# Will this change to a Trainium2 kernel pass its check?

The kernel runs 3 model parts in a row (gte, moonl, ernie) on the 8 cores of one Trainium2 chip. It is written with Tile and Bass and kept as a source tree under src/, which a build step joins into one file. The check builds it, runs it in the instruction-level simulator with the race detector on, and compares the outputs with a reference. The source before the change passes.

## The change

~~~diff
--- a/src/common/consts.py
+++ b/src/common/consts.py
@@ -1,11 +1,11 @@
 import numpy as np
 from src.common.arena import CONST, CONST_END, stack
 from src.common.isa import BF, F32, P
-from src.common.stream import load
 BIG = -float(2**100)
 ROWS = {"gte_g_a": (0, 6), "gte_b_a": (6, 6), "gte_g_m": (12, 6), "gte_b_m": (18, 6), "moonl_g_a": (24, 8), "moonl_g_m": (32, 8),
         "moonl_g_c": (40, 2), "ernie_g_a": (42, 8), "ernie_g_m": (50, 8)}
 NROWS = 58
+PARAMS = 13
 PLAN = stack(
     CONST, CONST_END,
     ("id_f", (P, P), F32), ("id", (P, P), BF), ("ones", (P, P), BF), ("mask_f", (P, P), F32), ("mask", (P, P), BF), ("swap_f", (P, P), F32),
@@ -32,11 +32,14 @@
         pair = "o (%s d) -> o x h d"
         nc.scalar.dma_start(row[:, 0:128].rearrange(pair % "x h", h=2, x=2), bias[:, 0:128].rearrange(pair % "h x", h=2, x=2)).then_inc(s.par_in, 16)
         nc.scalar.dma_start(row[:, 128:192], bias[:, 128:192]).then_inc(s.par_in, 16)
-def sp_loads(k):
-    c, ins = k.c, k.ins
-    out = [load(f"par{j % 3}", c.par_rows[row : row + n, :], ins[name][:].rearrange("(t p) -> t p", p=P)) for j, (name, (row, n)) in enumerate(ROWS.items())]
-    out += [load("ecs", c.ecs_rows[:, 64 * j : 64 * j + 64], ins[f"ernie_{n}"][:, :]) for j, n in enumerate(("cos", "sin"))]
-    return out + [load(n, getattr(c, n)[:], k.tables[n][:, :]) for n in ("mask_f", "swap_f")]
+def pool_loads(k):
+    c, ins, s = k.c, k.ins, k.s
+    moves = [(c.par_rows[row : row + n, :], ins[name][:].rearrange("(t p) -> t p", p=P)) for name, (row, n) in ROWS.items()]
+    moves += [(c.ecs_rows[:, 64 * j : 64 * j + 64], ins[f"ernie_{n}"][:, :]) for j, n in enumerate(("cos", "sin"))]
+    moves += [(getattr(c, n)[:], k.tables[n][:, :]) for n in ("mask_f", "swap_f")]
+    for dst, src in moves:
+        k.nc.gpsimd.dma_start(dst, src).then_inc(s.prm, 16)
+    assert len(moves) == PARAMS
 def pool(k):
     nc, c, s = k.nc, k.c, k.s
     nc.gpsimd.memset(c.zero[:], 0.0)
--- a/src/common/params.py
+++ b/src/common/params.py
@@ -1,9 +1,7 @@
-from src.common.consts import NROWS
-from src.common.stream import landed
+from src.common.consts import NROWS, PARAMS
 def pe(k):
     pe, c, s = k.nc.tensor, k.c, k.s
-    for j in range(3):
-        landed(k, pe, f"par{j}")
+    pe.wait_ge(s.prm, 16 * PARAMS)
     pe.wait_ge(s.dg, 8)
     pe.transpose(k.bank.bf(2, NROWS), c.par_rows[:], c.id[:NROWS, :NROWS]).then_inc(s.pcp, 1)
     pe.wait_ge(s.pcd, 1)
@@ -12,9 +10,8 @@
     last.then_inc(s.pcp, 1)
 def dve(k):
     dve, c, s = k.nc.vector, k.c, k.s
-    landed(k, dve, "ecs")
+    dve.wait_ge(s.prm, 16 * PARAMS)
     dve.tensor_copy(c.ecs_rep[:], c.ecs_rows[:].rearrange("p (j e) -> p j e", j=2).unsqueeze(3).to_broadcast([1, 2, 64, 2])).then_inc(s.pcd, 1)
-    landed(k, dve, "mask_f")
     dve.tensor_copy(c.mask[:], c.mask_f[:]).then_inc(s.pcd, 1)
     dve.wait_ge(s.pcp, 1)
     dve.tensor_copy(c.par[:], k.bank.bf(2, NROWS)).then_inc(s.pcd, 1)
--- a/src/common/sems.py
+++ b/src/common/sems.py
@@ -1,7 +1,7 @@
 from types import SimpleNamespace
 RING = 12
 NAMES = (
-    "boot", "par_in", "par", "cs4", "wh", "xp", "xt_d", "xt_a", "csp", "tab", "own", "ones", "pcp", "pcd",
+    "boot", "prm", "par_in", "par", "cs4", "wh", "xp", "xt_d", "xt_a", "csp", "tab", "own", "ones", "pcp", "pcd",
     "qk", "raw", "rp", "vp", "vv",
     "sm", "rd", "dg", "st", "p", "pv", "ls", "nm",
     "nz", "ns", "nc", "nq", "ng", "nl", "nr", "nt", "no",
--- a/src/gte/attn.py
+++ b/src/gte/attn.py
@@ -42,7 +42,6 @@
                            weights=lambda h, i: g.pT[:, h % 2, i, :], scale=SCALE, mx=g.mx, diag=g.diag, sums=sums, normal=normal)
 def pe(k, a):
     k.nc.tensor.wait_ge(k.s.rp, 30)
-    k.nc.tensor.wait_ge(k.s.own, 2)
     k.nc.tensor.wait_ge(k.s.vv, 3)
     k.nc.tensor.wait_ge(k.s.ones, 2)
     attention.pe(k, a)
--- a/src/gte/loads.py
+++ b/src/gte/loads.py
@@ -11,10 +11,11 @@
         out.append(load(f"w{n}", getattr(g, f"w{n}")[:], ins[f"gte_w_{n}"][:, :].rearrange("(p t) n -> p t n", p=128)))
     return out + [load("bv", g.bv[:], ins["gte_b_v"][:].partition_broadcast(128))]
 def own(k):
-    g, ins = k.g, k.ins
-    x = ins["gte_x"][:, :].rearrange("(j r) d -> r j d", r=8)[bass.ds(k.pid, 1)]
-    out = [load("xo", g.xo[0:64, :], x[:, 16:80, :].squeeze(0)), load("xo", g.xo[64:80, :], x[:, 0:16, :].squeeze(0))]
-    wo = ins["gte_w_o"][:, :].rearrange("(g x) d -> x g d", x=192)
+    g, x = k.g, k.ins["gte_x"][:, :].rearrange("(j r) d -> r j d", r=8)[bass.ds(k.pid, 1)]
+    return [load("xo", g.xo[0:64, :], x[:, 16:80, :].squeeze(0)), load("xo", g.xo[64:80, :], x[:, 0:16, :].squeeze(0))]
+def out_w(k):
+    g, wo = k.g, k.ins["gte_w_o"][:, :].rearrange("(g x) d -> x g d", x=192)
+    out = []
     for j in range(0, 4, 2):
         out += [load("gwo", g.woA[:, j : j + 2], wo[0:128, j : j + 2]), load("gwo", g.woB[64:128, j : j + 2], wo[128:192, j : j + 2])]
     return out
--- a/src/gte/turn.py
+++ b/src/gte/turn.py
@@ -39,7 +39,7 @@
 def pe_own(k):
     pe, g, s = k.nc.tensor, k.g, k.s
     landed(k, pe, "xo")
-    pe.wait_ge(s.vv, 3)
+    pe.wait_ge(s.dg, 8)
     for t in range(6):
         last = pe.transpose(k.bank.bf(3, 480)[:, 80 * t : 80 * t + 80], g.xo[:, t * 128 : t * 128 + 128], k.c.id[:80, :80])
     last.then_inc(s.own, 1)
--- a/src/schedule.py
+++ b/src/schedule.py
@@ -31,7 +31,7 @@
     land = [(k.g.land0, 12, 80), (k.m.land1, 16, 64)]
     clear = [stream.load("land", dst[:].rearrange("p r n -> p (r n)").rearrange("p (x n) -> p x n", n=512),
                          k.c.zero[:rows].unsqueeze(1).to_broadcast([rows, n, 512])) for dst, n, rows in land]
-    items = g_loads.gate_w(k) + m_loads.queries(k) + [gate(s.ones, 1)] + clear
+    items = g_loads.own(k) + m_loads.queries(k) + [gate(s.ones, 1)] + clear
     items += [gate(s.nm, 3)] + g_loads.up_w(k)
     items += [gate(s.no, 1)] + g_loads.down_w(k) + m_loads.latent(k) + m_loads.out_w(k)[:4]
     items += [gate(s.pt, 1), gate(s.up, 4)] + m_loads.out_w(k)[4:] + m_loads.gate_w(k)
@@ -42,13 +42,12 @@
     return items
 def sp(k):
     nc, s = k.nc, k.s
-    first = g_loads.inputs(k)
+    first = g_loads.inputs(k) + g_loads.out_w(k) + g_loads.gate_w(k)
     stream.issue(k, first, window=sems.RING)
     k.pid = nc.sync.partition_id()
-    small, rest = g_loads.own(k) + consts.sp_loads(k), loads(k)
-    k.at = stream.places(first + small + rest)
-    stream.issue(k, small, len(first), window=sems.RING)
-    stream.issue(k, rest, len(first + small))
+    rest = loads(k)
+    k.at = stream.places(first + rest)
+    stream.issue(k, rest, len(first))
     for arrived, n, done in ((s.l0, 2, s.done0), (s.l1, 4, s.done1)):
         nc.sync.wait_ge(s.rw, n)
         nc.sync.wait_ge(arrived, FIRST_GOT)
@@ -56,6 +55,7 @@
 def pool(k):
     nc, s = k.nc, k.s
     consts.pool(k)
+    consts.pool_loads(k)
     g_turn.pool(k)
     g_qkv.pool(k)
     g_attn.pool(k)
@@ -80,8 +80,8 @@
     k.pid_pe = k.nc.tensor.partition_id()
     g_turn.pe(k)
     g_qkv.pe(k)
+    g_attn.pe(k, k.ga)
     g_turn.pe_own(k)
-    g_attn.pe(k, k.ga)
     params.pe(k)
     g_oproj.pe(k)
     g_mlp.pe(k)
@@ -103,8 +103,8 @@
     k.nc.scalar.preload_act_table_set("natural_log_exp_and_others")
     g_turn.act(k)
     g_qkv.act(k)
+    attention.act(k, k.ga)
     g_turn.act_own(k)
-    attention.act(k, k.ga)
     g_oproj.act(k)
     g_mlp.act(k)
     m_inp.act(k)
~~~

## Review

The change moves small parameter loads to the gpsimd queue with a new semaphore prm and reorders own, gate_w and out_w loads. How does src/schedule.py order the engines and the loads today?

~~~text
$ cat -n src/schedule.py | sed -n '1,80p'
1	from types import SimpleNamespace
2	from src.common import arena, attention, consts, params, sems, stream
3	from src.common.exchange import FIRST_GOT, SENT
4	from src.ernie import attn as e_attn
5	from src.ernie import keys as e_keys
6	from src.ernie import loads as e_loads
7	from src.ernie import mlp as e_mlp
8	from src.ernie import oproj as e_oproj
9	from src.ernie import plan as e_plan
10	from src.ernie import qkv as e_qkv
11	from src.gte import attn as g_attn
12	from src.gte import loads as g_loads
13	from src.gte import mlp as g_mlp
14	from src.gte import oproj as g_oproj
15	from src.gte import plan as g_plan
16	from src.gte import qkv as g_qkv
17	from src.gte import rows as g_rows
18	from src.gte import turn as g_turn
19	from src.moonl import attn as m_attn
20	from src.moonl import inp as m_inp
21	from src.moonl import lift as m_lift
22	from src.moonl import loads as m_loads
23	from src.moonl import mlp as m_mlp
24	from src.moonl import oproj as m_oproj
25	from src.moonl import plan as m_plan
26	from src.moonl import proj as m_proj
27	from src.moonl import reorder as m_reorder
28	from src.moonl import rows as m_rows
29	def loads(k):
30	    s, gate = k.s, stream.gate
31	    land = [(k.g.land0, 12, 80), (k.m.land1, 16, 64)]
32	    clear = [stream.load("land", dst[:].rearrange("p r n -> p (r n)").rearrange("p (x n) -> p x n", n=512),
33	                         k.c.zero[:rows].unsqueeze(1).to_broadcast([rows, n, 512])) for dst, n, rows in land]
34	    items = g_loads.gate_w(k) + m_loads.queries(k) + [gate(s.ones, 1)] + clear
35	    items += [gate(s.nm, 3)] + g_loads.up_w(k)
36	    items += [gate(s.no, 1)] + g_loads.down_w(k) + m_loads.latent(k) + m_loads.out_w(k)[:4]
37	    items += [gate(s.pt, 1), gate(s.up, 4)] + m_loads.out_w(k)[4:] + m_loads.gate_w(k)
38	    items += [gate(s.rq, 6), gate(s.qx, 1)] + m_loads.up_w(k)[:5]
39	    items += [gate(s.nm, 5)] + m_loads.up_w(k)[5:]
40	    items += [gate(s.no, 5)] + m_loads.down_w(k) + e_loads.keys(k)
41	    items += [gate(s.pt, 2)] + e_loads.proj(k) + e_loads.values(k) + e_loads.out_w(k) + e_loads.mlp_w(k)
42	    return items
43	def sp(k):
44	    nc, s = k.nc, k.s
45	    first = g_loads.inputs(k)
46	    stream.issue(k, first, window=sems.RING)
47	    k.pid = nc.sync.partition_id()
48	    small, rest = g_loads.own(k) + consts.sp_loads(k), loads(k)
49	    k.at = stream.places(first + small + rest)
50	    stream.issue(k, small, len(first), window=sems.RING)
51	    stream.issue(k, rest, len(first + small))
52	    for arrived, n, done in ((s.l0, 2, s.done0), (s.l1, 4, s.done1)):
53	        nc.sync.wait_ge(s.rw, n)
54	        nc.sync.wait_ge(arrived, FIRST_GOT)
55	        nc.sync.nop().then_inc(done, 1)
56	def pool(k):
57	    nc, s = k.nc, k.s
58	    consts.pool(k)
59	    g_turn.pool(k)
60	    g_qkv.pool(k)
61	    g_attn.pool(k)
62	    g_oproj.pool(k)
63	    m_inp.pool(k)
64	    for t in range(8):
65	        m_reorder.pool(k, t)
66	    g_mlp.pool(k)
67	    stream.landed(k, nc.gpsimd, "land")
68	    m_proj.pool(k)
69	    m_lift.pool(k)
70	    g_rows.pool(k)
71	    e_mlp.clear(k)
72	    m_attn.pool(k)
73	    m_oproj.pool(k)
74	    m_mlp.pool(k)
75	    e_oproj.pool(k)
76	    m_rows.pool(k)
77	    e_mlp.pool(k)
78	    nc.gpsimd.wait_ge(s.sent, 18 * SENT)
79	def pe(k):
80	    k.pid_pe = k.nc.tensor.partition_id()
~~~

Nothing has been shown yet on the stream helpers. How do load, landed, issue and places in src/common/stream.py count and wait?

~~~text
$ cat -n src/common/stream.py | sed -n '1,80p'
1	from src.common.sems import RING
2	WINDOW = 4
3	def load(name, dst, src):
4	    return (name, dst, src)
5	def gate(sem, count):
6	    return (None, sem, count)
7	def places(items):
8	    at = {}
9	    for i, (name, _, _) in enumerate(x for x in items if x[0]):
10	        at.setdefault(name, []).append(i)
11	    return at
12	def issue(k, items, i=0, window=WINDOW):
13	    sp, ring = k.nc.sync, k.s.ring
14	    for name, a, b in items:
15	        if name is None:
16	            sp.wait_ge(a, b)
17	            continue
18	        for j in (i - RING, i - window):
19	            if j >= 0 and (j == i - window or window < RING):
20	                sp.wait_ge(ring[j % RING], 16 * (j // RING + 1))
21	        sp.dma_start(a, b).then_inc(ring[i % RING], 16)
22	        i += 1
23	def landed(k, engine, name):
24	    for i in k.at[name][-RING:]:
25	        engine.wait_ge(k.s.ring[i % RING], 16 * (i // RING + 1))
26	def rows(name, dst, src, tiles, step):
27	    view = src[:, :].rearrange("(t p) n -> p t n", p=128)
28	    return [load(name, dst[:, t : min(t + step, tiles)], view[:, t : min(t + step, tiles)]) for t in range(0, tiles, step)]
~~~

The stream code waits per ring slot, by index modulo 12, and issue waits for i-12 and i-window. Which banks, tiles and semaphores does src/gte/turn.py use in pe_own and act_own?

~~~text
$ cat -n src/gte/turn.py | sed -n '1,80p'
1	from src.common.isa import ALU, spread
2	from src.common.stream import landed
3	from src.gte.loads import ORDER
4	def pieces(tile):
5	    t = (128 * tile - 128) % 640
6	    out, row = [], 0
7	    while row < 128:
8	        n = min(128 - row, 320 - (t + row) % 320)
9	        out.append((row, n, (t + row) // 320, (t + row) % 320 // 8))
10	        row += n
11	    return out
12	def place(engine_copy, dst, src, tile):
13	    for row, n, half, j in pieces(tile):
14	        out = dst[:, :, 320 * half : 320 * half + 320].rearrange("p t (r j) -> p t r j", r=8)[..., j : j + n // 8]
15	        last = engine_copy(out, src[:, :, row : row + n].rearrange("p t (j r) -> p t r j", r=8))
16	    return last
17	def x_bank(k, n):
18	    return k.bank.bf(n % 2, 768).rearrange("p (t n) -> p t n", t=6)
19	def table_bank(k, j):
20	    return k.bank.bf(2 + j, 640)
21	def pe(k):
22	    pe, g, s = k.nc.tensor, k.g, k.s
23	    pe.wait_ge(s.boot, 17)
24	    for n, tile in enumerate(ORDER):
25	        landed(k, pe, f"x{tile}")
26	        if n >= 2:
27	            pe.wait_ge(s.xt_a if n % 2 else s.xt_d, n // 2)
28	        for t in range(6):
29	            last = pe.transpose(x_bank(k, n)[:, t, :], g.x[:, tile, t::6], k.c.id[:])
30	        last.then_inc(s.xp, 1)
31	    pe.wait_ge(s.par_in, 64)
32	    pe.transpose(k.bank.bf(4, 2), k.c.b_rows[:, 0:128], k.c.id[:2, :2])
33	    pe.transpose(k.bank.bf(4, 2, rows=(0, 64), at=2), k.c.b_rows[:, 128:192], k.c.id[:2, :2]).then_inc(s.csp, 1)
34	    pe.wait_ge(s.cs4, 3)
35	    for j in range(2):
36	        for tile in range(5):
37	            last = pe.transpose(table_bank(k, j)[:, 128 * tile : 128 * tile + 128], g.cs4[:, tile, j, :], k.c.id[:])
38	        last.then_inc(s.csp, 1)
39	def pe_own(k):
40	    pe, g, s = k.nc.tensor, k.g, k.s
41	    landed(k, pe, "xo")
42	    pe.wait_ge(s.vv, 3)
43	    for t in range(6):
44	        last = pe.transpose(k.bank.bf(3, 480)[:, 80 * t : 80 * t + 80], g.xo[:, t * 128 : t * 128 + 128], k.c.id[:80, :80])
45	    last.then_inc(s.own, 1)
46	def evacuate(k, engine_copy, engine, n, sem):
47	    engine.wait_ge(k.s.xp, n + 1)
48	    place(engine_copy, k.g.xT[:], x_bank(k, n), ORDER[n]).then_inc(sem, 1)
49	def table(k, engine_copy, engine, j, dst):
50	    engine.wait_ge(k.s.csp, j + 2)
51	    for tile in range(5):
52	        last = place(engine_copy, dst[:].unsqueeze(1), table_bank(k, j)[:, 128 * tile : 128 * tile + 128].unsqueeze(1), tile)
53	    last.then_inc(k.s.tab, 1)
54	def dve(k):
55	    nc, c, s = k.nc, k.c, k.s
56	    nc.vector.wait_ge(s.boot, 16)
57	    nc.vector.tensor_copy(c.id[:], c.id_f[:]).then_inc(s.boot, 1)
58	    for j in range(2):
59	        for q in range(4):
60	            nc.vector.memset(c.pick[32 * q : 32 * q + 32, j : j + 1], float(q % 2 == j))
61	    for n in (0, 2):
62	        evacuate(k, nc.vector.tensor_copy, nc.vector, n, s.xt_d)
63	    nc.vector.wait_ge(s.csp, 1)
64	    nc.vector.tensor_copy(c.qkb[:, 0:2], k.bank.bf(4, 2))
65	    nc.vector.tensor_copy(c.qkb[0:64, 2:4], k.bank.bf(4, 2, rows=(0, 64), at=2)).then_inc(s.par, 1)
66	    evacuate(k, nc.vector.tensor_copy, nc.vector, 4, s.xt_d)
67	    table(k, nc.vector.tensor_copy, nc.vector, 0, k.g.cosT)
68	def act(k):
69	    nc, s = k.nc, k.s
70	    for n in (1, 3):
71	        evacuate(k, nc.scalar.copy, nc.scalar, n, s.xt_a)
72	    table(k, nc.scalar.copy, nc.scalar, 1, k.g.sinT)
73	def act_own(k):
74	    k.nc.scalar.wait_ge(k.s.own, 1)
75	    k.nc.scalar.copy(k.g.xoT[:].rearrange("p t n -> p (t n)"), k.bank.bf(3, 480)).then_inc(k.s.own, 1)
76	def pool(k):
77	    nc, g, s = k.nc, k.g, k.s
78	    rows = lambda j: g.cs4[:, :, j].rearrange("p t (h d) -> p t h d", h=4)
79	    landed(k, nc.gpsimd, "cos")
80	    nc.gpsimd.tensor_copy(rows(0), spread(g.cs[:, 0], 2, 4)).then_inc(s.cs4, 1)
~~~

In src/schedule.py the old order runs own before attention. What does src/gte/attn.py do in each engine, and which counts does it wait for?

~~~text
$ cat -n src/gte/attn.py | sed -n '1,80p'
1	from types import SimpleNamespace
2	from src.common import attention, exchange
3	from src.gte.config import SCALE, TILES
4	DIAG = (((0, 0, 0, 128), (128, 1, 0, 128), (256, 2, 0, 64)), ((0, 2, 64, 64), (64, 3, 0, 128), (192, 4, 0, 128)), ((0, 5, 0, 128), (128, 6, 0, 128), (256, 7, 0, 64)))
5	def describe(k):
6	    nc, g = k.nc, k.g
7	    def queries(h):
8	        return g.qB[:] if h == 2 else g.qm[:, 320 * h : 320 * h + 320]
9	    def keys(h):
10	        return g.kB if h == 2 else g.kA
11	    def bank_m(n):
12	        return k.bank.f32(2 * (n % 2), 640, rows=(0, 64 if n == 7 else 128))
13	    def bank_t(h, i):
14	        return k.bank.f32(4 + (5 * h + i) % 2, 320)
15	    def scores(n):
16	        q = g.qm[:, 128 * n : 128 * n + 128] if n < 5 else g.qB[:, 128 * (n - 5) : min(320, 128 * (n - 4))]
17	        for cols in (slice(0, 512), slice(512, 640)):
18	            last = nc.tensor.matmul(bank_m(n)[:, cols], q, keys(n // 5 * 2)[:, cols], start=True, stop=True)
19	        return last
20	    def scores_t(h, i):
21	        st = bank_t(h, i)
22	        nc.tensor.matmul(st, keys(h)[:, 128 * i : 128 * i + 128], queries(h), start=True, stop=False)
23	        for j, (first, n, row, rows) in enumerate(DIAG[h]):
24	            on = slice(row, row + rows)
25	            last = nc.tensor.matmul(st[:, first : first + rows], k.c.ones[on, :], g.diag[on, n, on], start=False, stop=j == 2)
26	        return last
27	    def bank_v(h):
28	        return k.bank.f32(6 + h % 2, 320)
29	    def values(h, i):
30	        at = max(0, 128 * h - 64)
31	        return nc.tensor.matmul(bank_v(h), g.v[:, i, at : at + 128], g.pT[:, h % 2, i, :], start=i == 0, stop=i == 4)
32	    def sums(h):
33	        mix, ones = (slice(64, 128), slice(0, 64)) if h else (slice(0, 64), slice(64, 128))
34	        return bank_v(h)[ones, :], g.rc[mix, h % 2, :]
35	    def normal(h):
36	        mix = slice(64, 128) if h else slice(0, 64)
37	        out, mixed, recip = (g.mixB if h == 2 else g.mixA)[mix, :], bank_v(h)[mix, :], g.rc[mix, h % 2, :]
38	        if h != 1:
39	            return [(out, mixed, recip)]
40	        return [(out[:, 256:320], mixed[:, 0:64], recip[:, 0:64]), (out[:, 0:256], mixed[:, 64:320], recip[:, 64:320])]
41	    return SimpleNamespace(tiles=TILES, t=5, slots=2, m0=0, t0=0, h0=0, scores=scores, scores_t=scores_t, values=values, bank_m=bank_m, bank_t=bank_t,
42	                           weights=lambda h, i: g.pT[:, h % 2, i, :], scale=SCALE, mx=g.mx, diag=g.diag, sums=sums, normal=normal)
43	def pe(k, a):
44	    k.nc.tensor.wait_ge(k.s.rp, 30)
45	    k.nc.tensor.wait_ge(k.s.own, 2)
46	    k.nc.tensor.wait_ge(k.s.vv, 3)
47	    k.nc.tensor.wait_ge(k.s.ones, 2)
48	    attention.pe(k, a)
49	def pool(k):
50	    g, s = k.g, k.s
51	    pattern = "R p (S n) -> S p (R n)"
52	    k.nc.gpsimd.wait_ge(s.nm, 2)
53	    exchange.to_all(k, g.recvA[:], g.mixA[:], s.xa, "rearrange", pattern, n=40)
54	    k.nc.gpsimd.wait_ge(s.nm, 3)
55	    exchange.to_all(k, g.recvB[64:128, :], g.mixB[64:128, :], s.xb, "rearrange", pattern, n=40)
~~~

The order of the engines after line 80 of src/schedule.py is still unread. What follows the moved calls on pe and act?

~~~text
$ cat -n src/schedule.py | sed -n '79,158p'
79	def pe(k):
80	    k.pid_pe = k.nc.tensor.partition_id()
81	    g_turn.pe(k)
82	    g_qkv.pe(k)
83	    g_turn.pe_own(k)
84	    g_attn.pe(k, k.ga)
85	    params.pe(k)
86	    g_oproj.pe(k)
87	    g_mlp.pe(k)
88	    m_inp.pe(k)
89	    m_proj.pe(k)
90	    g_rows.pe(k)
91	    m_lift.pe(k)
92	    m_attn.pe(k, k.ma)
93	    m_oproj.pe(k)
94	    m_mlp.pe(k, lambda g: [e_keys.pe(k, n) for n in range(3 * g, 3 * g + 3)])
95	    e_qkv.pe(k)
96	    e_attn.pe(k)
97	    m_rows.pe(k)
98	    e_oproj.pe(k)
99	    e_mlp.pe(k)
100	    e_mlp.finish_pe(k)
101	def act(k):
102	    consts.act_loads(k)
103	    k.nc.scalar.preload_act_table_set("natural_log_exp_and_others")
104	    g_turn.act(k)
105	    g_qkv.act(k)
106	    g_turn.act_own(k)
107	    attention.act(k, k.ga)
108	    g_oproj.act(k)
109	    g_mlp.act(k)
110	    m_inp.act(k)
111	    m_proj.act(k)
112	    m_lift.act(k)
113	    attention.act(k, k.ma)
114	    m_oproj.act(k)
115	    m_mlp.act(k, lambda g: [e_keys.take(k, n) for n in range(3 * g, 3 * g + 3) if n % 2])
116	    e_qkv.act(k)
117	    e_attn.act(k)
118	    e_oproj.act(k)
119	    e_mlp.act(k)
120	def dve(k):
121	    k.pid_dve = k.nc.vector.partition_id()
122	    g_turn.dve(k)
123	    g_qkv.dve(k)
124	    attention.dve(k, k.ga)
125	    params.dve(k)
126	    g_oproj.dve(k)
127	    g_mlp.dve(k, lambda g: [m_reorder.dve(k, t) for t in (2 * g, 2 * g + 1)])
128	    m_inp.dve(k)
129	    m_proj.dve(k)
130	    g_rows.dve(k)
131	    m_lift.dve(k)
132	    attention.dve(k, k.ma)
133	    m_oproj.dve(k)
134	    m_mlp.dve(k, lambda g: [e_keys.take(k, n) for n in range(3 * g, 3 * g + 3) if n % 2 == 0])
135	    e_qkv.dve(k)
136	    e_attn.dve(k)
137	    m_rows.dve(k)
138	    e_oproj.dve(k)
139	    e_mlp.dve(k)
140	    e_mlp.finish_dve(k)
141	def run(tc, ins, outs):
142	    nc = tc.nc
143	    k = SimpleNamespace(tc=tc, nc=nc, ins=ins, outs=outs, s=sems.make(tc), bank=arena.Banks(nc), tables=consts.tables(nc))
144	    k.c, k.g, k.m, k.e = (arena.place(nc, p) for p in (consts.PLAN, g_plan.PLAN, m_plan.PLAN, e_plan.PLAN))
145	    k.ga, k.ma = g_attn.describe(k), m_attn.describe(k)
146	    with tc.tile_critical(name="layers"):
147	        for program in (sp, pool, pe, act, dve):
148	            program(k)
149	    out = outs[0][:, :].rearrange("(j r) d -> j r d", r=8)
150	    nc.sync.dma_start(out[16:80], k.g.land0[0:64])
151	    nc.sync.dma_start(out[0:16], k.g.land0[64:80])
152	    nc.sync.dma_start(outs[1][:, :].rearrange("(i r) d -> i r d", r=8), k.m.land1[:])
153	    nc.sync.dma_start(outs[2][:, :], k.e.erows[:])
~~~

The stream code showed no reader of the small loads. What does src/common/consts.py place, load and compute, and in which order on the pool engine?

~~~text
$ cat -n src/common/consts.py | sed -n '1,80p'
1	import numpy as np
2	from src.common.arena import CONST, CONST_END, stack
3	from src.common.isa import BF, F32, P
4	from src.common.stream import load
5	BIG = -float(2**100)
6	ROWS = {"gte_g_a": (0, 6), "gte_b_a": (6, 6), "gte_g_m": (12, 6), "gte_b_m": (18, 6), "moonl_g_a": (24, 8), "moonl_g_m": (32, 8),
7	        "moonl_g_c": (40, 2), "ernie_g_a": (42, 8), "ernie_g_m": (50, 8)}
8	NROWS = 58
9	PLAN = stack(
10	    CONST, CONST_END,
11	    ("id_f", (P, P), F32), ("id", (P, P), BF), ("ones", (P, P), BF), ("mask_f", (P, P), F32), ("mask", (P, P), BF), ("swap_f", (P, P), F32),
12	    ("b_rows", (2, 192), BF), ("qkb", (P, 4), F32), ("pick", (P, 2), F32), ("par_rows", (NROWS, P), BF), ("par", (P, NROWS), F32), ("ecs_rows", (1, 128), BF), ("ecs_rep", (1, 2, 64, 2), BF), ("ecs", (P, 2), F32), ("eps", (P, 2), F32), ("zero", (P, 512), BF),
13	)
14	def tables(nc):
15	    r, i = np.divmod(np.arange(P), 16)
16	    token = 8 * i + r
17	    mask = np.where(token[:, None] >= token[None, :], 0.0, BIG).astype(np.float32)
18	    swap = np.zeros((P, P), np.float32)
19	    even = np.arange(0, P, 2)
20	    swap[even + 1, even] = -1.0
21	    swap[even, even + 1] = 1.0
22	    return {"id_f": nc.inline_tensor(np.eye(P, dtype=np.float32), "id_tab"), "mask_f": nc.inline_tensor(mask, "mask_tab"),
23	            "swap_f": nc.inline_tensor(swap, "swap_tab")}
24	def col(k, name):
25	    row, n = ROWS[name]
26	    return k.c.par[:, row : row + n]
27	def act_loads(k):
28	    nc, c, ins, s = k.nc, k.c, k.ins, k.s
29	    nc.scalar.dma_start(c.id_f[:], k.tables["id_f"][:, :]).then_inc(s.boot, 16)
30	    for j, n in enumerate("qk"):
31	        row, bias = c.b_rows[j : j + 1, :], ins[f"gte_b_{n}"][:].unsqueeze(0)
32	        pair = "o (%s d) -> o x h d"
33	        nc.scalar.dma_start(row[:, 0:128].rearrange(pair % "x h", h=2, x=2), bias[:, 0:128].rearrange(pair % "h x", h=2, x=2)).then_inc(s.par_in, 16)
34	        nc.scalar.dma_start(row[:, 128:192], bias[:, 128:192]).then_inc(s.par_in, 16)
35	def sp_loads(k):
36	    c, ins = k.c, k.ins
37	    out = [load(f"par{j % 3}", c.par_rows[row : row + n, :], ins[name][:].rearrange("(t p) -> t p", p=P)) for j, (name, (row, n)) in enumerate(ROWS.items())]
38	    out += [load("ecs", c.ecs_rows[:, 64 * j : 64 * j + 64], ins[f"ernie_{n}"][:, :]) for j, n in enumerate(("cos", "sin"))]
39	    return out + [load(n, getattr(c, n)[:], k.tables[n][:, :]) for n in ("mask_f", "swap_f")]
40	def pool(k):
41	    nc, c, s = k.nc, k.c, k.s
42	    nc.gpsimd.memset(c.zero[:], 0.0)
43	    nc.gpsimd.memset(c.eps[:, 0:1], 1e-5)
44	    nc.gpsimd.memset(c.eps[:, 1:2], 1e-6)
45	    nc.gpsimd.memset(c.ones[:], 1.0).then_inc(s.ones, 1)
~~~

The change also touches the shared attention order. What does src/common/attention.py wait for and write on pe and act?

~~~text
$ cat -n src/common/attention.py | sed -n '1,80p'
1	from src.common.isa import ACT, ALU, AX
2	def pe(k, a):
3	    pe, s = k.nc.tensor, k.s
4	    def score(n):
5	        if n >= a.slots:
6	            pe.wait_ge(s.dg, a.m0 + n - a.slots + 1)
7	        a.scores(n).then_inc(s.sm, 1)
8	    def mix(h, i):
9	        if i == 0 and h >= 2:
10	            pe.wait_ge(s.nm, a.h0 + h - 1)
11	        pe.wait_ge(s.p, a.t0 + a.t * h + i + 1)
12	        last = a.values(h, i)
13	        if i == a.t - 1:
14	            last.then_inc(s.pv, 1)
15	    for n in a.tiles[0]:
16	        score(n)
17	    for h, tiles in enumerate(a.tiles):
18	        ahead = a.tiles[h + 1] if h + 1 < len(a.tiles) else ()
19	        for i in range(a.t):
20	            n = a.t * h + i
21	            if n >= 2:
22	                pe.wait_ge(s.p, a.t0 + n - 1)
23	            if i == 0:
24	                pe.wait_ge(s.dg, a.m0 + tiles[-1] + 1)
25	            a.scores_t(h, i).then_inc(s.st, 1)
26	            if i < len(ahead):
27	                score(ahead[i])
28	            if i:
29	                mix(h, i - 1)
30	        mix(h, a.t - 1)
31	def act(k, a):
32	    act, s = k.nc.scalar, k.s
33	    def normal(h):
34	        sums, recip = a.sums(h)
35	        act.wait_ge(s.pv, a.h0 + h + 1)
36	        act.activation(recip, sums, ACT.Ln).then_inc(s.ls, 1)
37	        act.wait_ge(s.ls, 2 * (a.h0 + h) + 1)
38	        act.activation(recip, recip, ACT.Exp, scale=-1.0).then_inc(s.ls, 1)
39	    for h in range(len(a.tiles)):
40	        for i in range(a.t):
41	            act.wait_ge(s.st, a.t0 + a.t * h + i + 1)
42	            act.activation(a.weights(h, i), a.bank_t(h, i), ACT.Exp, scale=a.scale).then_inc(s.p, 1)
43	            if h and i == 1:
44	                normal(h - 1)
45	    normal(len(a.tiles) - 1)
46	def dve(k, a):
47	    dve, s = k.nc.vector, k.s
48	    def maxima(n):
49	        ps = a.bank_m(n)
50	        rows = ps.shape[0]
51	        dve.wait_ge(s.sm, a.m0 + n + 1)
52	        dve.tensor_reduce(a.mx[:rows, n : n + 1], ps, axis=AX.X, op=ALU.max).then_inc(s.rd, 1)
53	        dve.wait_ge(s.rd, a.m0 + n + 1)
54	        dve.tensor_scalar(a.diag[:rows, n, :rows], k.c.id[:rows, :rows], a.mx[:rows, n : n + 1], -1.0, op0=ALU.mult, op1=ALU.mult).then_inc(s.dg, 1)
55	    def normal(h):
56	        dve.wait_ge(s.ls, 2 * (a.h0 + h) + 2)
57	        for out, mixed, recip in a.normal(h):
58	            last = dve.tensor_tensor(out, mixed, recip, op=ALU.mult)
59	        last.then_inc(s.nm, 1)
60	    for h, tiles in enumerate(a.tiles):
61	        for n in tiles:
62	            maxima(n)
63	        if h >= 2:
64	            normal(h - 2)
65	    for h in range(max(0, len(a.tiles) - 2), len(a.tiles)):
66	        normal(h)
~~~

The semaphores own, pcp, pcd and dg may lose or gain orders. Where does every file under src set or wait for them?

~~~text
$ grep -rnE 's\.(own|pcp|pcd|dg|ones|vv|par)\b' src
src/gte/turn.py:42:    pe.wait_ge(s.vv, 3)
src/gte/turn.py:45:    last.then_inc(s.own, 1)
src/gte/turn.py:65:    nc.vector.tensor_copy(c.qkb[0:64, 2:4], k.bank.bf(4, 2, rows=(0, 64), at=2)).then_inc(s.par, 1)
src/gte/turn.py:74:    k.nc.scalar.wait_ge(k.s.own, 1)
src/gte/turn.py:75:    k.nc.scalar.copy(k.g.xoT[:].rearrange("p t n -> p (t n)"), k.bank.bf(3, 480)).then_inc(k.s.own, 1)
src/gte/attn.py:45:    k.nc.tensor.wait_ge(k.s.own, 2)
src/gte/attn.py:46:    k.nc.tensor.wait_ge(k.s.vv, 3)
src/gte/attn.py:47:    k.nc.tensor.wait_ge(k.s.ones, 2)
src/gte/qkv.py:19:            pe.wait_ge(s.par, 1)
src/gte/qkv.py:41:    act.wait_ge(s.par, 1)
src/gte/qkv.py:84:        dve.tensor_tensor(out, heads(v_bank(k, i)), bias, op=ALU.add).then_inc(s.vv, 1)
src/gte/qkv.py:92:    pool.memset(g.v[:].rearrange("p t (h d) -> p t h d", d=64)[:, :, 1::2], 1.0).then_inc(s.ones, 1)
src/gte/oproj.py:27:    dve.wait_ge(s.own, 2)
src/ernie/mlp.py:41:    k.nc.gpsimd.memset(k.e.x2A[:, 1:8, :], 0.0).then_inc(k.s.ones, 1)
src/ernie/mlp.py:42:    k.nc.gpsimd.memset(k.e.parts[:, 1:8, :], 0.0).then_inc(k.s.ones, 1)
src/ernie/mlp.py:43:    k.nc.gpsimd.wait_ge(k.s.ones, 5)
src/moonl/attn.py:43:    pe.wait_ge(s.vv, 4)
src/moonl/attn.py:44:    pe.wait_ge(s.ones, 3)
src/moonl/lift.py:36:    dve.tensor_copy(m.mv[:].rearrange("p b (x e) -> p b x e", e=64)[:, :, 0::2], k.bank.f32(2, 512).rearrange("p (b h e) -> p b h e", b=4, h=2)).then_inc(s.vv, 1)
src/moonl/lift.py:39:    pool.memset(m.mv[:, :, 64:128], 1.0).then_inc(s.ones, 1)
src/moonl/lift.py:40:    pool.wait_ge(s.ones, 3)
src/moonl/oproj.py:13:    pe.wait_ge(s.dg, 16)
src/schedule.py:34:    items = g_loads.gate_w(k) + m_loads.queries(k) + [gate(s.ones, 1)] + clear
src/schedule.py:48:    small, rest = g_loads.own(k) + consts.sp_loads(k), loads(k)
src/common/params.py:7:    pe.wait_ge(s.dg, 8)
src/common/params.py:8:    pe.transpose(k.bank.bf(2, NROWS), c.par_rows[:], c.id[:NROWS, :NROWS]).then_inc(s.pcp, 1)
src/common/params.py:9:    pe.wait_ge(s.pcd, 1)
src/common/params.py:12:    last.then_inc(s.pcp, 1)
src/common/params.py:16:    dve.tensor_copy(c.ecs_rep[:], c.ecs_rows[:].rearrange("p (j e) -> p j e", j=2).unsqueeze(3).to_broadcast([1, 2, 64, 2])).then_inc(s.pcd, 1)
src/common/params.py:18:    dve.tensor_copy(c.mask[:], c.mask_f[:]).then_inc(s.pcd, 1)
src/common/params.py:19:    dve.wait_ge(s.pcp, 1)
src/common/params.py:20:    dve.tensor_copy(c.par[:], k.bank.bf(2, NROWS)).then_inc(s.pcd, 1)
src/common/params.py:21:    dve.wait_ge(s.pcp, 2)
src/common/params.py:22:    dve.tensor_copy(c.ecs[:], k.bank.f32(3, 2)).then_inc(s.pcd, 1)
src/common/consts.py:45:    nc.gpsimd.memset(c.ones[:], 1.0).then_inc(s.ones, 1)
src/common/attention.py:6:            pe.wait_ge(s.dg, a.m0 + n - a.slots + 1)
src/common/attention.py:24:                pe.wait_ge(s.dg, a.m0 + tiles[-1] + 1)
src/common/attention.py:54:        dve.tensor_scalar(a.diag[:rows, n, :rows], k.c.id[:rows, :rows], a.mx[:rows, n : n + 1], -1.0, op0=ALU.mult, op1=ALU.mult).then_inc(s.dg, 1)
~~~

The regions of memory are named in the arena file that consts imports. Which byte ranges does src/common/arena.py define?

~~~text
$ cat -n src/common/arena.py | sed -n '1,80p'
1	from types import SimpleNamespace
2	from src.common.isa import BF, F32, P
3	KB = 1024
4	CONST, CONST_END = 16 * KB, 21 * KB
5	LAND, LAND_END = 21 * KB, 58 * KB
6	ACTS, ACTS_END = 58 * KB, 97 * KB
7	W0, W1, W2, W3, END = 97 * KB, 142 * KB, 154 * KB, 186 * KB, 223 * KB + 512
8	BANK = 512
9	def place(nc, plan):
10	    return SimpleNamespace(**{n: nc.alloc_sbuf_tensor_at(n, list(shape), dtype, offset=off) for n, (off, shape, dtype) in plan.items()})
11	def stack(start, end, *items):
12	    plan, at = {}, start
13	    for name, shape, dtype in items:
14	        size = 4 if dtype == F32 else 2
15	        for n in shape[1:]:
16	            size *= n
17	        plan[name] = (at, shape, dtype)
18	        at += (size + 31) // 32 * 32
19	    assert at <= end, (items[0][0], at, end)
20	    return plan
21	class Banks:
22	    def __init__(self, nc):
23	        self.all = nc.alloc_psum_tensor("banks", [P, 8 * BANK], F32)
24	    def f32(self, bank, cols, rows=(0, P), at=0):
25	        return self.all[rows[0]:rows[1], bank * BANK + at : bank * BANK + at + cols]
26	    def bf(self, bank, cols, rows=(0, P), at=0):
27	        return self.all[rows[0]:rows[1], bank * BANK + at // 2 : bank * BANK + (at + cols) // 2].bitcast(BF)
~~~

src/common/params.py lines 10 to 12 follow a wait for pcd at 1, and src/gte/turn.py line 75 reads bank 3 on scalar. Does params.pe write the same part of bank 3 and what orders it after line 75?

~~~text
$ cat -n src/common/params.py | sed -n '1,24p'
1	from src.common.consts import NROWS
2	from src.common.stream import landed
3	def pe(k):
4	    pe, c, s = k.nc.tensor, k.c, k.s
5	    for j in range(3):
6	        landed(k, pe, f"par{j}")
7	    pe.wait_ge(s.dg, 8)
8	    pe.transpose(k.bank.bf(2, NROWS), c.par_rows[:], c.id[:NROWS, :NROWS]).then_inc(s.pcp, 1)
9	    pe.wait_ge(s.pcd, 1)
10	    for j in range(2):
11	        last = pe.matmul(k.bank.f32(3, 1, at=j), c.ecs_rep[0:1, j].rearrange("p e x -> p (e x)"), c.ones[0:1, 0:1], start=True, stop=True)
12	    last.then_inc(s.pcp, 1)
13	def dve(k):
14	    dve, c, s = k.nc.vector, k.c, k.s
15	    landed(k, dve, "ecs")
16	    dve.tensor_copy(c.ecs_rep[:], c.ecs_rows[:].rearrange("p (j e) -> p j e", j=2).unsqueeze(3).to_broadcast([1, 2, 64, 2])).then_inc(s.pcd, 1)
17	    landed(k, dve, "mask_f")
18	    dve.tensor_copy(c.mask[:], c.mask_f[:]).then_inc(s.pcd, 1)
19	    dve.wait_ge(s.pcp, 1)
20	    dve.tensor_copy(c.par[:], k.bank.bf(2, NROWS)).then_inc(s.pcd, 1)
21	    dve.wait_ge(s.pcp, 2)
22	    dve.tensor_copy(c.ecs[:], k.bank.f32(3, 2)).then_inc(s.pcd, 1)
~~~

The matmul of src/common/params.py line 11 writes bank 3 columns 0 and 1 after the waits of params.pe for the parameter loads, dg 8 and pcd 1, and line 75 of src/gte/turn.py reads them. The lines read give pe no wait on own after act_own once line 45 of src/gte/attn.py is removed. Does the check report the unordered accesses to PSUM bank 3?

## Verdict

1. The change puts thirteen small loads on gpsimd under prm, reorders the weight loads, and moves pe_own and act_own behind attention, without the pe wait for own 2.
2. prm: nine ROWS, two cos/sin and two tables make 13; both waits ask for the full 16*13, so partial arrivals cannot meet them. The moved ring loads keep places() and issue() indices in step. Both close.
3. pe_own writing bank 3: attention uses it for odd n (attn.py line 12); dg 8 follows the last maximum read (attention.py lines 51 to 54), and vv 3 was waited for earlier by pe. Closed.
4. No cycle: act_own waits for own 1, pe_own for dg 8 and the xo loads; dve waits for own 2 only in oproj.py line 27, after params.dve.
5. Heaviest risk: act_own (turn.py line 75) reads bank 3, 480 BF columns, which are F32 columns 0 to 239. params.pe line 11 writes F32 columns 0 and 1 there. Formerly pe waited for own 2 before attention. Now the waits between pe_own and that matmul are prm, dg 8 and pcd 1. pcd 1 comes from dve after ls 6, which act sets before act_own, so it orders nothing after that copy. The write and the read are unordered: it fires.

Forecast: data race.

## The check

~~~text
tile_stack_gte_moonl_ernie.py: 42 modules, 1621 lines
E   concourse.bass_interp.WorkerRaceCondition: Worker process crashed during simulation: 1 (exit code 1), 2 (exit code 1), 3 (exit code 1), 4 (exit code 1), 5 (exit code 1), 6 (exit code 1), 7 (exit code 1), 8 (exit code 1)
E   Worker 1 raised bass_rust.PsumBankConflict: PSUM bank conflict (core 0): PE WRITE(banks) and the earlier Activation READ(banks) both use PSUM bank 3, partitions 0-31, and nothing orders them: the earlier instruction is Activation instruction #41 and engine PE is only synchronized with Activation instructions through #40. Two engines may not access one 2048-byte PSUM bank within the same 32-partition quadrant at the same time, reads included and whether or not their bytes overlap (here partitions 0-127 on Activation and 0-127 on PE): the bank is one single-ported RAM per partition and the hardware does not arbitrate. On trn2 the NEFF runs to completion and NRT reports TRAINIUM_NC_ERROR_TYPE_PSUM_COLLISION (NRT_EXEC_COMPLETED_WITH_ERR, code 1004), a colliding read can return corrupted data and a colliding Activation or DVE write is mostly dropped; measured for every pairing of a PE write, an Activation read or write and a DVE read or write in one block, clean across quadrants and across banks. Order the two with a semaphore wait, or put them on different banks. (neuron-cc's schedul
E   Prior Instruction I-5975 : ACT TensorCopy wait:S[own]>=1 out=[dt.bfloat16@timed_kernel/xoT_114_set:[[480, 128], [1, 480]]] in=[dt.bfloat16@banks_set+3072:[[8192, 128], [1, 480]]]  update:S[own]++1 layer=timed_kernel
E   Current Instruction I-4264 :  PE Matmult wait:S[pcd]>=1 out=[dt.float32@banks_set+1536:[[4096, 128], [1, 1]]] in=[dt.bfloat16@timed_kernel/ones_96_set:[[128, 1], [1, 1]], dt.bfloat16@timed_kernel/ecs_rep_106_set:[[256, 1], [1, 128]]] start_tensor_calc=True stop_tensor_calc=True tile_size=(32, 128) tile_position=(0, 0)  layer=timed_kernel
E   Prior READ AP: PhysicalAccessPattern(ap=[[8192, 128], [1, 480]], offset=3072, dtype=dt.bfloat16, dynamic_ap_info=None, memref='banks', memsetref='banks_set', shape_register=None, bass_ap=None)
E   Current WRITE AP: PhysicalAccessPattern(ap=[[4096, 128], [1, 1]], offset=1536, dtype=dt.float32, dynamic_ap_info=None, memref='banks', memsetref='banks_set', shape_register=None, bass_ap=None)
E   Prior Instruction Traceback:
E     File "test_sim_stack_gte_moonl_ernie.py", line 1161, in test_tile_stack_gte_moonl_ernie
E       _rtest()
E     File "test_sim_stack_gte_moonl_ernie.py", line 867, in test_tile_stack_gte_moonl_ernie
E       _ret = tile_stack_gte_moonl_ernie_kernel(tc, ins, outs)
E     File "src/main.py:6, in tile_stack_gte_moonl_ernie_kernel
E       schedule__run(tc, ins, outs)
E     File "src/schedule.py:148, in schedule__run
E       program(k)
E     File "src/schedule.py:107, in schedule__act
E       gte_turn__act_own(k)
E     File "src/gte/turn.py:75, in gte_turn__act_own
E       k.nc.scalar.copy(k.g.xoT[:].rearrange("p t n -> p (t n)"), k.bank.bf(3, 480)).then_inc(k.s.own, 1)
E   Current Instruction Traceback:
E     File "test_sim_stack_gte_moonl_ernie.py", line 1161, in test_tile_stack_gte_moonl_ernie
E       _rtest()
E     File "test_sim_stack_gte_moonl_ernie.py", line 867, in test_tile_stack_gte_moonl_ernie
E       _ret = tile_stack_gte_moonl_ernie_kernel(tc, ins, outs)
E     File "src/main.py:6, in tile_stack_gte_moonl_ernie_kernel
E       schedule__run(tc, ins, outs)
E     File "src/schedule.py:148, in schedule__run
E       program(k)
E     File "src/schedule.py:85, in schedule__pe
E       common_params__pe(k)
E     File "src/common/params.py:9, in common_params__pe
E       last = pe.matmul(k.bank.f32(3, 1, at=j), c.ecs_rep[0:1, j].rearrange("p e x -> p (e x)"), c.ones[0:1, 0:1], start=True, stop=True)
E   (The other workers' errors are in this exception's `raised`, and on stderr.)
1 failed
~~~

## Finding the cause

The check confirmed the unordered bank 3 accesses: scalar copy of src/gte/turn.py line 75, then the pe matmul of src/common/params.py. PE was synchronized with Activation up to instruction 40 and the copy is 41. Does a wait of pe for own 2 ahead of that matmul cure the conflict, with no further one behind it?

The message names a PSUM bank conflict: the Activation copy of act_own (src/gte/turn.py line 75) reads bank 3, and the PE matmul into bank 3 in params.pe (src/common/params.py) starts after the waits for prm, dg 8 and pcd 1, none of which covers the copy. The change put act_own behind attention.act and removed the pe wait for own 2 in src/gte/attn.py line 45. The latest Activation work that PE's waits cover reaches it through dve: act's last Exp sets ls 6, dve normalises, copies ecs_rep and sets pcd 1. The copy comes after that Exp on Activation, so pcd 1 does not cover it. The copy itself sets own to 2, and pe no longer waits for it before reusing the bank. In the patch pe waits for own 2 ahead of that matmul.

~~~diff
--- a/src/common/params.py
+++ b/src/common/params.py
@@ -4,6 +4,7 @@
     pe.wait_ge(s.prm, 16 * PARAMS)
     pe.wait_ge(s.dg, 8)
     pe.transpose(k.bank.bf(2, NROWS), c.par_rows[:], c.id[:NROWS, :NROWS]).then_inc(s.pcp, 1)
+    pe.wait_ge(s.own, 2)
     pe.wait_ge(s.pcd, 1)
     for j in range(2):
         last = pe.matmul(k.bank.f32(3, 1, at=j), c.ecs_rep[0:1, j].rearrange("p e x -> p (e x)"), c.ones[0:1, 0:1], start=True, stop=True)
~~~

The check likely passes: pe sets own 1 in pe_own before it waits, so act_own can finish and set own 2 without needing anything later from pe, and the bank 3 matmul then follows the copy. The new orders of the loads likely bring no further conflict.

~~~text
tile_stack_gte_moonl_ernie.py: 42 modules, 1622 lines
Relative error of output 0 in the simulator: 3.659e-03
Relative error of output 1 in the simulator: 6.453e-03
Relative error of output 2 in the simulator: 8.099e-03
1 passed
~~~

## Why

The change moved act_own in src/schedule.py behind attention.act and removed the pe wait for own 2 from src/gte/attn.py. The scalar copy into xoT (src/gte/turn.py line 75) reads PSUM bank 3, and the matmul in src/common/params.py writes columns of that bank. The pe wait for pcd 1 covers Activation up to the Exp that sets ls 6, which comes before the copy. The first run reported PsumBankConflict on these two instructions: PE was synchronized with Activation through #40, and the copy is #41. With pe.wait_ge(s.own, 2) added ahead of that matmul, the changed kernel passed. In these runs the bank 3 matmul held where pe had waited for the count that the copy sets, and failed where its waits covered only Activation work before the copy.

Read before the verdict: src/schedule.py:1-80, src/common/stream.py:1-80, src/gte/turn.py:1-80, src/gte/attn.py:1-80, src/schedule.py:79-158, src/common/consts.py:1-80, src/common/attention.py:1-80, src/common/arena.py:1-80, src/common/params.py:1-24.
